# Will this change to a Trainium2 kernel pass its check?

The kernel runs 3 model parts in a row (pythia1b, helium, granmoe) on the 8 cores of one Trainium2 chip. It is written with Tile and Bass and kept as a source tree under src/, which a build step joins into one file. The check builds it, runs it in the instruction-level simulator with the race detector on, and compares the outputs with a reference. The source before the change passes.

## The change

~~~diff
--- a/src/common/order.py
+++ b/src/common/order.py
@@ -25,6 +25,9 @@
     def finish(self, names, *marks):
         for name in names.split():
             self.finished[name] = marks
+    def finish_others(self, mark):
+        rest = [name for name in self.k.a.touched if name not in self.finished and not name.startswith("bank")]
+        self.finish(" ".join(rest), mark)
     def finish_loads(self, names):
         for name in names.split():
             self.finished[name] = self.k.stream.marks(name)
--- a/src/schedule.py
+++ b/src/schedule.py
@@ -41,15 +41,13 @@
     store.decoded(k)
 def finish_first(k, section):
     section.finish("hid_b", k.keys_read)
-    section.finish("h_hid h_root", k.joined[6])
+    section.finish("h_hid h_root h_tmp0 h_tmp1", k.joined[6])
     section.finish("w_o w_down recv_x", k.now("pe"))
     section.finish("h_down", k.now("pe"))
     for bank in k.banks[:4]:
         section.finish(f"bank{bank.number}", *bank.free)
     section.finish("x w_v w_q w_k h_a h_m w_up", k.up_done)
     section.finish("w_gate h_up_lo h_up_hi h_in0 h_in1 recv_b0 recv_b1", k.gate_up_done)
-    section.finish("rows_8 rows_1 row_trig trig_raw rope_tab rope_tmp junk q_t k_t v_r probs probs_t", k.gate_up_done)
-    section.finish("g_wq g_wk g_wv f_tmp send_b h_sq", k.gate_up_done)
     section.finish("recv_early own_early fold_tmp", k.piece_early)
     section.finish("k_past", k.keys_read)
     section.finish("hid_a", k.hid_ready[0, 7])
@@ -63,7 +61,8 @@
     section.finish("g_x g_mix", k.cleared)
     section.finish("x_own", k.small["rest"].now())
     section.finish("rows_2", k.small["biases"].now())
-    section.finish("send_h", k.now("act"))
+    section.finish("send_h send_x", k.now("act"))
+    section.finish_others(k.gate_up_done)
 def forget_first(k):
     k.hid_ready, k.joined = {key: None for key in k.hid_ready}, [None] * 7
     k.mixed = k.folded_early = k.keys_repeated = k.cleared = k.kept = None
~~~

## Review

The change replaces two explicit lists of finish marks in src/schedule.py by a catch-all in src/common/order.py. This read is to show how finished, finish, touched and the marks work in src/common/order.py: what consumes the finished table?

~~~text
$ cat -n src/common/order.py | sed -n '1,80p'
1	from typing import NamedTuple
2	ENGINES = ("pe", "act", "dve", "pool", "sp")
3	class Mark(NamedTuple):
4	    sem: object
5	    value: int
6	    section: str | None
7	class Count:
8	    def __init__(self, k, name, step=1):
9	        self.k, self.sem, self.step, self.value = k, k.tc.alloc_semaphore(name), step, 0
10	    def mark(self, inst):
11	        inst.then_inc(self.sem, self.step)
12	        self.value += self.step
13	        return self.now()
14	    def now(self):
15	        return Mark(self.sem, self.value, self.k.section.name)
16	class Bank:
17	    def __init__(self, number):
18	        self.number, self.free = number, ()
19	class Past(dict):
20	    def __missing__(self, name):
21	        return None
22	class Section:
23	    def __init__(self, k, name, ends):
24	        self.k, self.name, self.ends, self.finished = k, name, ends, {}
25	    def finish(self, names, *marks):
26	        for name in names.split():
27	            self.finished[name] = marks
28	    def finish_loads(self, names):
29	        for name in names.split():
30	            self.finished[name] = self.k.stream.marks(name)
31	    def __enter__(self):
32	        k = self.k
33	        assert k.section is None
34	        k.section, k.seen = self, {}
35	        for count in k.all_counts():
36	            count.value = 0
37	        for bank in k.banks:
38	            bank.free = ()
39	        k.a.touched.clear()
40	        k.loaded = Past()
41	        self.done = {}
42	        k.tc.no_sync_barrier()
43	        self.critical = k.tc.tile_critical(name=self.name, done=self.done)
44	        self.critical.__enter__()
45	        return self
46	    def __exit__(self, kind, value, trace):
47	        k = self.k
48	        if kind is None:
49	            self.list_done()
50	        k.section = None
51	        stop = self.critical.__exit__(kind, value, trace)
52	        if kind is None:
53	            k.tc.no_sync_barrier()
54	        return stop
55	    def list_done(self):
56	        k = self.k
57	        ends = [k.counts[name].now() for name in self.ends if k.counts[name].value]
58	        lists = {(m.sem, m.value): [] for marks in self.finished.values() for m in marks}
59	        free = {f"bank{b.number}": b.free for b in k.banks}
60	        for name in sorted(k.a.touched):
61	            marks = self.finished.get(name) or free.get(name) or ends
62	            for mark in marks:
63	                assert mark.section == self.name, f"{name}: finished at a mark of section {mark.section}"
64	                lists.setdefault((mark.sem, mark.value), []).append(k.a.whole(name))
65	        for c in k.all_counts():
66	            if c.value:
67	                lists.setdefault((c.sem, c.value), [])
68	        self.done.update(lists)
69	def hold(k, engine, marks):
70	    for mark in marks:
71	        if mark is None:
72	            continue
73	        assert mark.section in (None, k.section.name), f"a mark of section {mark.section} is waited for in {k.section.name}"
74	        key = (id(engine), id(mark.sem))
75	        if k.seen.get(key, 0) < mark.value:
76	            engine.wait_ge(mark.sem, mark.value)
77	            k.seen[key] = mark.value
~~~

The read showed that list_done, lines 55 to 68, gives each touched name its finish marks, then its bank's, then the section's ends, and fills the done table of tile_critical. Next is src/schedule.py: which names lack a finish before the change, and where does finish_first stand?

~~~text
$ cat -n src/schedule.py | sed -n '1,80p'
1	from src.common import consts, exchange, store, vectors
2	from src.common.exchange import arrival, row_transfer, sent
3	from src.common.kit import take
4	from src.common.shapes import OWN
5	from src.granmoe import body as g_body
6	from src.granmoe import finish as g_finish
7	from src.granmoe import load as g_load
8	from src.granmoe import prepare
9	from src.granmoe import project
10	from src.helium import body as h_body
11	from src.helium import load as h_load
12	from src.pythia1b import load, norm, prompt, second
13	def run(k):
14	    with k.open("constants", ends=("pool",)):
15	        consts.emit(k)
16	        norm.constants(k)
17	        prepare.constants(k)
18	    with k.open("first") as section:
19	        layer_one(k)
20	        layer_two(k)
21	        finish_first(k, section)
22	        store.rows_landed(k, section, "rows_b")
23	        store.rows_landed(k, section, "rows_early", k.piece_early)
24	    store.prompt_b(k)
25	    store.prompt_early(k)
26	    with k.open("second") as section:
27	        forget_first(k)
28	        end_of_layer_two(k)
29	        layer_three(k)
30	        section.finish("rows_h0", k.pieces_h[0])
31	        section.finish("rows_h1", k.pieces_h[1])
32	        section.finish("g_part recv_z", k.part_z)
33	        section.finish("g_rows", k.residual_kept)
34	        section.finish("rows_late", *k.pieces_late)
35	    stored(k, "rows_h0", store.helium_0)
36	    stored(k, "rows_h1", store.helium_1)
37	    stored(k, "rows_late", store.prompt_late)
38	    with k.open("final"):
39	        g_finish.fold(k, 1)
40	        exchange.all_sent(k)
41	    store.decoded(k)
42	def finish_first(k, section):
43	    section.finish("hid_b", k.keys_read)
44	    section.finish("h_hid h_root", k.joined[6])
45	    section.finish("w_o w_down recv_x", k.now("pe"))
46	    section.finish("h_down", k.now("pe"))
47	    for bank in k.banks[:4]:
48	        section.finish(f"bank{bank.number}", *bank.free)
49	    section.finish("x w_v w_q w_k h_a h_m w_up", k.up_done)
50	    section.finish("w_gate h_up_lo h_up_hi h_in0 h_in1 recv_b0 recv_b1", k.gate_up_done)
51	    section.finish("rows_8 rows_1 row_trig trig_raw rope_tab rope_tmp junk q_t k_t v_r probs probs_t", k.gate_up_done)
52	    section.finish("g_wq g_wk g_wv f_tmp send_b h_sq", k.gate_up_done)
53	    section.finish("recv_early own_early fold_tmp", k.piece_early)
54	    section.finish("k_past", k.keys_read)
55	    section.finish("hid_a", k.hid_ready[0, 7])
56	    section.finish("mix_t", k.mixed)
57	    section.finish("own_b", k.folded_b)
58	    section.finish("f_q f_k f_v", k.weights_folded)
59	    section.finish("keys_t", k.keys_repeated)
60	    section.finish("recv_y0 recv_y1", k.h_in_ready[1, 7])
61	    section.finish("y_last", k.kept)
62	    section.finish("recv_z", k.parts_cleared)
63	    section.finish("g_x g_mix", k.cleared)
64	    section.finish("x_own", k.small["rest"].now())
65	    section.finish("rows_2", k.small["biases"].now())
66	    section.finish("send_h", k.now("act"))
67	def forget_first(k):
68	    k.hid_ready, k.joined = {key: None for key in k.hid_ready}, [None] * 7
69	    k.mixed = k.folded_early = k.keys_repeated = k.cleared = k.kept = None
70	def stored(k, rows, out):
71	    with k.open(rows) as section:
72	        store.rows_landed(k, section, rows)
73	    out(k)
74	def layer_one(k):
75	    for sp_half, act_half in zip(load.prompt(k, 0), load.prompt(k, 1)):
76	        k.stream.load(k.sp, *sp_half)
77	        k.stream.load(k.act, *act_half)
78	    vectors.load_gains(k)
79	    vectors.load_small(k)
80	    k.stream.feed(load.projections(k) + load.up(k) + load.out(k))
~~~

The read showed the finish lists of lines 42 to 66 in src/schedule.py, with run calling rows_landed twice after finish_first. The catch-all hands gate_up_done to other touched names of section first. Next lines of src/schedule.py: where does gate_up_done lie relative to later work in layer_one and layer_two?

~~~text
$ cat -n src/schedule.py | sed -n '80,159p'
80	    k.stream.feed(load.projections(k) + load.up(k) + load.out(k))
81	    vectors.load_own(k)
82	    k.stream.feed(g_load.projections(k) + g_load.keys(k))
83	    prompt.projections(k, prompt.front(k))
84	    k.stream.feed(h_load.gate(k) + h_load.up_low(k), k.k_filled)
85	    prompt.attention_and_up(k)
86	    k.hold(k.pool, k.softmax_done)
87	    project.clear(k)
88	    second.up_first_half(k)
89	    k.stream.feed(h_load.up_high(k), k.up_done)
90	    second.down_second_half(k)
91	    second.turn_keys(k)
92	    k.folded_b = [second.gather_half_b(k, lane) for lane in range(2)][-1]
93	    prepare.repeat_keys(k)
94	    second.down_early(k, range(0, 16, 2))
95	    second.send_early(k)
96	    second.turn_half_b(k, second.RESIDUAL_BANK)
97	    halves = [row_transfer(k.a["piece_b"][:, n, :], k.a["rows_b"][:, n]) for n in range(2)]
98	    exchange.to_root(k, [exchange.Job("rows_b", halves, (*k.pieces_b, arrival(k, "y1")))])
99	    k.stream.feed(h_load.down(k), arrival(k, "y1"), sent(k, "y1"), sent(k, "part_early"))
100	    project.keep_residual(k)
101	    prepare.load_library(k)
102	    h_body.squares(k, 0)
103	    h_body.squares(k, 1)
104	def layer_two(k):
105	    h_body.inputs(k)
106	    exchange.signal(k, "read", k.kept, *k.squared, k.h_in_ready[1, 7])
107	    h_body.gate_and_up(k)
108	    exchange.to_root(k, [from_first_columns(k, "rows_early", k.piece_early, arrival(k, "y1"))])
109	    exchange.signal(k, "gated", k.gate_up_done)
110	    prepare.clear_parts(k)
111	    h_body.down_first(k)
112	    exchange.gather(k, "x", k.a["send_x"], k.a["recv_x"], k.shared, arrival(k, "read"))
113	def end_of_layer_two(k):
114	    k.stream.feed(g_load.values(k) + g_load.output(k), arrival(k, "x"), sent(k, "rows_early"))
115	    take(h_body.down_lane(k, 0))
116	    h_body.send_lane(k, 0)
117	def layer_three(k):
118	    lane_1 = h_body.down_lane(k, 1)
119	    take(lane_1, 2)
120	    g_body.decode(k, lane_1)
121	    second.send_late(k, k.late_parts, arrival(k, "gated"))
122	    g_body.late_rows(k)
123	    z = exchange.Job("z", [(lambda rank: k.a["recv_z"][:, rank, :], k.a["g_part"])], (k.part_z,), from_root=False)
124	    rows = [from_first_columns(k, f"rows_h{n}", k.pieces_h[n]) for n in range(2)]
125	    exchange.to_root(k, [*rows, z, from_first_columns(k, "rows_late", *k.pieces_late)])
126	def from_first_columns(k, rows, *ready):
127	    return exchange.Job(rows, [row_transfer(k.a[rows][:, :OWN], k.a[rows])], ready, from_root=False)
~~~

layer_two, lines 104 to 112 of src/schedule.py, places clear_parts, down_first and the x gather after gate_up_done. The names in the catch-all come from k.a.touched; the places of the tensors are not shown so far. This grep over src/ is to show the lines where tensors are placed: which files hold the tables of places?

~~~text
$ grep -rnE 'send_x|send_h|h_tmp|w_out|h_sq|place\(' src
src/schedule.py:52:    section.finish("g_wq g_wk g_wv f_tmp send_b h_sq", k.gate_up_done)
src/schedule.py:66:    section.finish("send_h", k.now("act"))
src/schedule.py:112:    exchange.gather(k, "x", k.a["send_x"], k.a["recv_x"], k.shared, arrival(k, "read"))
src/build.py:20:    return SRC.parent / (module.replace(".", "/") + ".py")
src/build.py:47:        self.prefix = "" if name == "src.main" else name.removeprefix("src.").replace(".", "_") + "__"
src/build.py:181:    def place(name):
src/build.py:186:                place(x)
src/build.py:191:            place(name)
src/build.py:195:        where.append((len(out), name.replace(".", "/") + ".py"))
src/helium/down.py:20:        k.shared = k.done(name, copy(k.a["send_x"][:, 24 * d : 24 * d + 24], out[:, FIRST:]))
src/helium/down.py:21:    kept = k.done(name, copy(k.a["send_h"][:, d, :], out))
src/helium/body.py:51:    send = exchange.lane_of(k.a["send_h"], lane)
src/helium/norm.py:15:    k.squared += (k.done("act", k.act.activation(k.a["h_sq"][:, lane], k.a[f"recv_y{lane}"], ACT.Square)),)
src/helium/norm.py:17:    lane_0, lane_1 = k.a["h_sq"][:, 0], k.a["h_sq"][:, 1]
src/helium/norm.py:28:        last = k.pe.matmul(out, k.a["ones"], k.a["h_sq"][:, 0, r, :], start=r == 0, stop=r == 1)
src/helium/plan.py:9:    ("h_sq", "act", 21504, (P, 2, 8, HALF), BF16, "gate_up", "gate_up"),
src/helium/plan.py:14:    ("h_tmp0", "act", 33792, (P, 2, HALF), F32, "gate_up", "singles"),
src/helium/plan.py:15:    ("h_tmp1", "act", 35328, (P, 2, HALF), F32, "gate_up", "singles"),
src/helium/plan.py:16:    ("send_h", "act", 21504, (P, TILES, HALF), BF16, "hdown", "decode"),
src/helium/plan.py:17:    ("send_x", "const", 5632, (P, 192), BF16, "hdown", "decode"),
src/helium/gate_up.py:35:    tmp, root = k.a[f"h_tmp{f % 2}"][:rows], k.a["h_root"][:rows].unsqueeze(1).broadcast_to([rows, 2, HALF])
src/helium/gate_up.py:42:    tmp = k.a[f"h_tmp{f % 2}"][: tile_rows(f)]
~~~

The grep showed send_x placed in zone const at 5632. Hazards: send_x released on act marks while another engine or its transfer uses it; names touched after gate_up_done; h_tmp tiles. The grep named src/helium/body.py as user of send_h. This read is to show the order of work in gate_and_up, down_first, down_lane and send_lane: what follows gate_up_done inside section first, and which engine copies into send_x?

~~~text
$ cat -n src/helium/body.py | sed -n '1,70p'
1	from src.common import exchange
2	from src.common.exchange import arrival, sent
3	from src.common.fold import to_rows
4	from src.common.shapes import EARLY, OWN
5	from src.helium import down, gate_up, norm
6	from src.pythia1b import finish
7	DOWN_BANKS = (0, 1, 2, 3)
8	EARLY_BANK, ROOT_BANK = 1, 7
9	LAST_BANK = 7
10	def squares(k, lane):
11	    norm.squares(k, lane, sent(k, "part_b0"), sent(k, "part_b1"))
12	def inputs(k):
13	    k.h_in_ready = {}
14	    for lane in range(2):
15	        norm.scale_input(k, lane)
16	    norm.add_squares(k)
17	def gate_and_up(k):
18	    k.joined, k.gated = [None] * 7, [None] * 7
19	    k.act.preload_act_table_set("natural_log_exp_and_others")
20	    opened = finish.residual(k, "early", EARLY_BANK)
21	    filled = gate_up.together(k, (0, 1, 2))
22	    norm.root(k, ROOT_BANK)
23	    k.act.preload_act_table_set("silu_and_others")
24	    gate_up.scale(k, 0, filled)
25	    gate_up.scale(k, 1, filled)
26	    for f in range(4):
27	        gate_up.join(k, f)
28	        gate_up.scale(k, f + 2, filled if f == 0 else gate_up.single(k, f + 2))
29	        if f == 1:
30	            k.folded_early = finish.fold_early(k, EARLY_BANK, opened)
31	    early_rows(k)
32	    gate_up.join(k, 4)
33	    gate_up.join(k, 5)
34	    gate_up.scale(k, 6, gate_up.single(k, 6))
35	    gate_up.join(k, 6)
36	    k.gate_up_done = k.now("pe")
37	def early_rows(k):
38	    (k.piece_early,) = to_rows(k, k.a["own_early"], [(slice(0, EARLY), k.a["rows_early"][:, :OWN])], EARLY_BANK, ("act",), k.folded_early)
39	def down_first(k):
40	    for d in range(3):
41	        down.product(k, d, DOWN_BANKS[d], range(6))
42	    for d in range(8):
43	        bank = LAST_BANK if d == 7 else DOWN_BANKS[d % 4]
44	        down.keep_part(k, d, bank, down.product(k, d, bank, range(6, 7) if d < 3 else range(7)), "act")
45	def down_lane(k, lane):
46	    for n, d in enumerate(range(8 + lane, 16, 2)):
47	        bank = DOWN_BANKS[n % 4]
48	        down.keep_part(k, d, bank, down.product(k, d, bank, range(7)), "dve" if n % 2 else "act")
49	        yield
50	def send_lane(k, lane):
51	    send = exchange.lane_of(k.a["send_h"], lane)
52	    exchange.scatter(k, f"part_h{lane}", send, k.a[f"recv_h{lane}"], k.now("act"), k.now("dve"), arrival(k, "gated"))
~~~

The grep named src/helium/gate_up.py for h_tmp0 and h_tmp1, whose release moves to joined[6]. This read is to show the engines that write and read them: does joined[6] come after each of those accesses?

~~~text
$ cat -n src/helium/gate_up.py | sed -n '1,60p'
1	from src.common.kit import ACT, ALU
2	from src.common.shapes import HALF
3	from src.helium.config import tile_rows
4	BANKS = (0, 2, 3, 4, 5, 6, 7)
5	def _weights(k, name, i, lane, f):
6	    if name == "w_gate":
7	        block, load = k.a["w_gate"][:, i, :], f"w_gate{i}"
8	    elif i < 6:
9	        block, load = k.a["h_up_lo"][:, i, :], f"h_up_lo{i}"
10	    else:
11	        block, load = k.a["h_up_hi"][:, i - 6, :], f"h_up_hi{i - 6}"
12	    return block.rearrange("p (j c) -> p j c", j=2)[:, lane, 128 * f : 128 * f + tile_rows(f)], k.loaded[load]
13	ORDER = [(lane, i) for lane in range(2) for i in range(6)] + [(lane, i) for i in (6, 7) for lane in range(2)]
14	def _product(k, f, which, lane, i):
15	    w, loaded = _weights(k, ("w_gate", "h_up")[which], i, lane, f)
16	    k.hold(k.pe, k.h_in_ready[lane, i], loaded)
17	    out, first, last = k.a.f32(BANKS[f], tile_rows(f), 2, HALF)[:, which, :], (lane, i) == ORDER[0], (lane, i) == ORDER[-1]
18	    return k.pe.matmul(out, w, k.a[f"h_in{lane}"][:, i, :], start=first and which == 0, stop=last, skip_group_check=True)
19	def together(k, tiles):
20	    for f in tiles:
21	        k.bank(BANKS[f])
22	    for lane, i in ORDER:
23	        for f in tiles:
24	            for which in range(2):
25	                inst = _product(k, f, which, lane, i)
26	    return k.done("pe", inst)
27	def single(k, f):
28	    k.bank(BANKS[f])
29	    for which in range(2):
30	        for lane, i in ORDER:
31	            inst = _product(k, f, which, lane, i)
32	    return k.done("pe", inst)
33	def scale(k, f, filled):
34	    rows = tile_rows(f)
35	    tmp, root = k.a[f"h_tmp{f % 2}"][:rows], k.a["h_root"][:rows].unsqueeze(1).broadcast_to([rows, 2, HALF])
36	    k.hold(k.dve, filled, k.root_ready, k.joined[f - 2] if f > 1 else None)
37	    scaled = k.done("dve", k.dve.tensor_tensor(tmp, k.a.f32(BANKS[f], rows, 2, HALF), root, ALU.mult))
38	    k.release(BANKS[f], scaled)
39	    k.hold(k.act, scaled)
40	    k.gated[f] = k.done("act", k.act.activation(tmp[:, 0, :], tmp[:, 0, :], ACT.Silu))
41	def join(k, f):
42	    tmp = k.a[f"h_tmp{f % 2}"][: tile_rows(f)]
43	    k.hold(k.dve, k.gated[f])
44	    k.joined[f] = k.done("dve", k.dve.tensor_tensor(k.a["h_hid"][: tile_rows(f), f, :], tmp[:, 0, :], tmp[:, 1, :], ALU.mult))
~~~

The grep placed some helium tiles only. This grep over src/ for rows of the placement tables is to show tiles with zone, offset and phases: which tiles lie under const 5632 and which names no explicit list names?

~~~text
$ grep -rnE '^    \("[a-z_0-9]+", "(const|w1)", ' src
src/common/consts.py:9:    ("ident", "const", 1856, (P, P), BF16, "front", "final"),
src/common/consts.py:10:    ("ones", "const", 2112, (P, P), BF16, "front", "final"),
src/common/consts.py:11:    ("causal", "const", 2368, (P, P), BF16, "front", "final"),
src/common/consts.py:12:    ("turn", "const", 2624, (64, 64), BF16, "front", "final"),
src/common/consts.py:13:    ("eps", "const", 2752, (P, 1), F32, "front", "final"),
src/common/consts.py:14:    ("eps_ln", "const", 2784, (P, 1), F32, "front", "final"),
src/pythia1b/plan.py:4:    ("x", "w1", 0, (P, 3, 2048), BF16, "front", "front"),
src/pythia1b/plan.py:5:    ("w_v", "w1", 12288, (P, 2, 2048), BF16, "front", "qk"),
src/pythia1b/plan.py:6:    ("w_q", "w1", 20480, (P, 2, 2048), BF16, "front", "qk"),
src/pythia1b/plan.py:7:    ("w_k", "w1", 28672, (P, 2, 2048), BF16, "front", "qk"),
src/pythia1b/plan.py:8:    ("h_a", "w1", 36864, (P, TILES, T), BF16, "front", "qk"),
src/pythia1b/plan.py:9:    ("h_m", "w1", 49280, (P, TILES, T), BF16, "front", "up"),
src/pythia1b/plan.py:31:    ("send_early", "w1", 56832, (P, TILES, EARLY), BF16, "down_b", "gate_up"),
src/pythia1b/plan.py:33:    ("send_late", "w1", 26624, (P, TILES, LATE), BF16, "hdown", "decode"),
src/pythia1b/plan.py:34:    ("recv_late", "w1", 42496, (P, 8, 2 * LATE), BF16, "hdown", "decode"),
src/pythia1b/plan.py:35:    ("own_b", "const", 4096, (P, 2, HALF), BF16, "down_b", "decode"),
src/pythia1b/plan.py:36:    ("own_early", "const", 4864, (P, 2, EARLY), BF16, "gate_up", "singles"),
src/pythia1b/plan.py:41:    ("rows_late", "w1", 32768, (LATE, 2048), BF16, "hdown", "final"),
src/pythia1b/plan.py:42:    ("gains", "const", 0, (P, 88), F32, "front", "final"),
src/pythia1b/plan.py:43:    ("rows_8", "const", 4096, (9, 1024), BF16, "front", "front"),
src/pythia1b/plan.py:44:    ("rows_1", "const", 352, (4, P), BF16, "front", "front"),
src/pythia1b/plan.py:47:    ("bias", "const", 928, (P, 20), F32, "front", "final"),
src/pythia1b/plan.py:48:    ("stats", "const", 1024, (P, 3, 24), F32, "front", "front"),
src/pythia1b/plan.py:49:    ("moments", "const", 1312, (P, 3, 2), F32, "front", "front"),
src/pythia1b/plan.py:50:    ("norm_scale", "const", 1344, (P, 3), F32, "front", "front"),
src/pythia1b/plan.py:51:    ("act_sums", "const", 1376, (P, 4), F32, "front", "front"),
src/pythia1b/plan.py:52:    ("row_max", "const", 1408, (P, 3, 2), F32, "front", "down_a"),
src/pythia1b/plan.py:53:    ("row_sum", "const", 1440, (P, 3, 2), F32, "front", "down_a"),
src/granmoe/plan.py:8:    ("v_past", "w1", 44544, (ROWS, LANES, SEQS * HEAD), BF16, "hdown", "decode"),
src/granmoe/plan.py:18:    ("recv_z", "w1", 38400, (P, 8, 256), BF16, "hdown", "final"),
src/granmoe/plan.py:19:    ("g_trig", "const", 3264, (P, 2, 32), BF16, "front", "final"),
src/granmoe/plan.py:20:    ("row_trig", "const", 1472, (1, 2, 32), BF16, "front", "front"),
src/granmoe/plan.py:21:    ("parity", "const", 2816, (P, PAIRS, 2, 2), F32, "front", "final"),
src/granmoe/plan.py:22:    ("pick_new", "const", 3008, (NEW + 1, P), BF16, "front", "final"),
src/granmoe/plan.py:23:    ("g_x", "const", 3392, (P, TILES, PADDED), BF16, "up", "decode"),
src/granmoe/plan.py:24:    ("g_sq", "w1", SMALL + 512, (P, TILES, SEQS), BF16, "hdown", "decode"),
src/granmoe/plan.py:25:    ("g_root", "w1", SMALL + 896, (P, SEQS), F32, "hdown", "decode"),
src/granmoe/plan.py:26:    ("g_mask", "w1", SMALL + 992, (P, PAIRS, 2, 2), F32, "hdown", "decode"),
src/granmoe/plan.py:27:    ("g_q", "w1", SMALL + 1184, (P, PAIRS, 2, 2), BF16, "hdown", "decode"),
src/granmoe/plan.py:28:    ("g_ktmp", "w1", SMALL + 1280, (P, PAIRS, 2), F32, "hdown", "decode"),
(56 lines in all)
~~~

The table rows for zones w2, w3 and act are needed beside const and w1. This grep is to show those rows over the whole of src/: which tiles are placed there and in which phases?

~~~text
$ grep -rnE '^    \("[a-z_0-9]+", "(w2|w3|act)", ' src
src/pythia1b/plan.py:10:    ("w_up", "w2", 0, (P, 2, 8192), BF16, "front", "up"),
src/pythia1b/plan.py:11:    ("w_o", "w3", 0, (P, 2, 2048), BF16, "front", "decode"),
src/pythia1b/plan.py:12:    ("w_down", "w3", 8192, (P, 8, 2048), BF16, "front", "decode"),
src/pythia1b/plan.py:13:    ("hid_b", "act", 0, (P, 8, HALF), BF16, "attend", "down_b"),
src/pythia1b/plan.py:14:    ("hid_a", "act", 3072, (P, 8, HALF), BF16, "up", "decode"),
src/pythia1b/plan.py:15:    ("q_t", "act", 6144, (P, 2, T), BF16, "qk", "attend"),
src/pythia1b/plan.py:16:    ("k_t", "act", 7680, (P, 2, T), BF16, "qk", "attend"),
src/pythia1b/plan.py:17:    ("trig_raw", "act", 9216, (32, 2, T // 32, 32), BF16, "front", "qk"),
src/pythia1b/plan.py:18:    ("junk", "act", 12288, (P, 2048), BF16, "front", "front"),
src/pythia1b/plan.py:19:    ("v_r", "act", 13824, (P, 3, OWN), BF16, "qk", "attend"),
src/pythia1b/plan.py:20:    ("probs", "act", 11520, (P, 3, T), BF16, "attend", "attend"),
src/pythia1b/plan.py:21:    ("probs_t", "act", 9216, (P, 3, T), BF16, "attend", "attend"),
src/pythia1b/plan.py:22:    ("mix_t", "act", 15360, (P, 2, T), BF16, "attend", "decode"),
src/pythia1b/plan.py:23:    ("rope_tab", "act", 16896, (64, 2, T), BF16, "front", "attend"),
src/pythia1b/plan.py:24:    ("rope_tmp", "act", 18432, (64, 2, T), F32, "attend", "attend"),
src/pythia1b/plan.py:25:    ("x_own", "act", 66176, (P, 3, OWN), BF16, "front", "decode"),
src/pythia1b/plan.py:26:    ("send_b", "act", 21504, (P, TILES, HALF), BF16, "down_b", "down_a"),
src/pythia1b/plan.py:27:    ("recv_b0", "act", 27648, (P, 8, HALF), BF16, "front", "down_a"),
src/pythia1b/plan.py:28:    ("recv_b1", "act", 30720, (P, 8, HALF), BF16, "front", "down_a"),
src/pythia1b/plan.py:29:    ("recv_y0", "act", 6144, (P, 8, HALF), BF16, "down_b", "gate_up"),
src/pythia1b/plan.py:30:    ("recv_y1", "act", 9216, (P, 8, HALF), BF16, "down_b", "gate_up"),
src/pythia1b/plan.py:32:    ("recv_early", "act", 16896, (P, 8, 2 * EARLY), BF16, "down_b", "singles"),
src/pythia1b/plan.py:37:    ("fold_tmp", "act", 12288, (P, 2, 2 * EARLY), F32, "down_b", "decode"),
src/pythia1b/plan.py:38:    ("piece_b", "act", 67712, (96, 2, OWN), BF16, "down_a", "gate_up"),
src/pythia1b/plan.py:39:    ("rows_b", "act", 36864, (96, 2, 2048), BF16, "down_a", "singles"),
src/pythia1b/plan.py:40:    ("rows_early", "act", 45056, (P, 2048), BF16, "gate_up", "singles"),
src/pythia1b/plan.py:45:    ("rows_2", "act", 68736, (15, OWN), BF16, "front", "decode"),
src/pythia1b/plan.py:46:    ("pick_biases", "act", 69248, (3, P), BF16, "front", "decode"),
src/granmoe/plan.py:6:    ("k_past", "act", 36864, (ROWS, SEQS, LANES * HEAD), BF16, "front", "down_b"),
src/granmoe/plan.py:7:    ("v_stage", "act", 36864, (ROWS, SEQS, LANES * HEAD), BF16, "hdown", "decode"),
src/granmoe/plan.py:9:    ("g_wq", "act", 49152, (P, TILES, 2 * HEAD), BF16, "front", "up"),
src/granmoe/plan.py:10:    ("g_wk", "act", 51200, (P, TILES, HEAD), BF16, "front", "up"),
src/granmoe/plan.py:11:    ("g_wv", "act", 52224, (P, TILES, HEAD), BF16, "front", "up"),
src/granmoe/plan.py:12:    ("f_tmp", "act", 53248, (P, 2, TILES * HEAD), F32, "front", "up"),
src/granmoe/plan.py:13:    ("g_wo", "w2", 28672, (P, 2, 1024), BF16, "hdown", "final"),
src/granmoe/plan.py:14:    ("keys_t", "act", 49152, (P, PAIRS, COLUMNS), BF16, "down_b", "decode"),
src/granmoe/plan.py:15:    ("f_q", "act", 57984, (P, TILES, 2, 2 * HEAD), BF16, "front", "decode"),
src/granmoe/plan.py:16:    ("f_k", "act", 62080, (P, TILES, 2 * HEAD), BF16, "front", "decode"),
src/granmoe/plan.py:17:    ("f_v", "act", 64128, (P, TILES, 2 * HEAD), BF16, "front", "decode"),
src/helium/plan.py:8:    ("h_down", "w2", 0, (P, 7, 2048), BF16, "down_b", "hdown"),
(52 lines in all)
~~~

The reads showed gate_up_done set at src/helium/body.py line 36 from the pe count, send_x copied on act in down_first (body.py line 44, down.py line 20) and h_tmp read last by join on dve. The table shows send_early at w1 56832, a touched name of no list. A new hazard is its transfer against gate_up_done. In src/common/kit.py, which counts are default ends?

~~~text
$ cat -n src/common/kit.py | sed -n '1,80p'
1	from itertools import islice
2	from concourse import mybir
3	from src.common.order import ENGINES, Bank, Count, Section, hold
4	from src.common.stream import Stream
5	ALU = mybir.AluOpType
6	ACT = mybir.ActivationFunctionType
7	class Kit:
8	    def __init__(self, tc, arena, ins, outs):
9	        self.tc, self.nc, self.a, self.ins, self.outs = tc, tc.nc, arena, ins, outs
10	        self.pe, self.act, self.dve = tc.nc.tensor, tc.nc.scalar, tc.nc.vector
11	        self.pool, self.sp = tc.nc.gpsimd, tc.nc.sync
12	        self.counts = {name: Count(self, "count_" + name) for name in ENGINES}
13	        self.banks = [Bank(b) for b in range(8)]
14	        self.section, self.seen = None, {}
15	        self.stream = Stream(self)
16	        self.small = {name: Count(self, "small_" + name, step=16) for name in ("gains", "trig", "biases", "rest")}
17	        self.loaded, self.ports, self.squared = {}, {}, ()
18	    def all_counts(self):
19	        return [*self.counts.values(), *self.stream.slots, *self.small.values()]
20	    def open(self, name, ends=("pe", "act", "dve")):
21	        return Section(self, name, ends)
22	    def hold(self, engine, *marks):
23	        hold(self, engine, marks)
24	    def done(self, engine, inst):
25	        return self.counts[engine].mark(inst)
26	    def settle(self, engine, inst):
27	        mark = self.done(engine, inst)
28	        self.hold(getattr(self, engine), mark)
29	        return mark
30	    def now(self, engine):
31	        return self.counts[engine].now()
32	    def bank(self, number):
33	        self.hold(self.pe, *self.banks[number].free)
34	        self.banks[number].free = ()
35	    def release(self, number, *marks):
36	        self.banks[number].free += marks
37	def take(steps, n=99):
38	    for _ in islice(steps, n):
39	        pass
~~~

The default ends are pe, act and dve. The table rows under granmoe use the name SMALL, whose value was not printed. This read of src/granmoe/plan.py is to show it and the remaining rows: which tiles of phases hdown to decode lie over w1 56832 and the other catch-all names?

~~~text
$ cat -n src/granmoe/plan.py | sed -n '1,60p'
1	from src.common.arena import BF16, F32
2	from src.common.shapes import P
3	from src.granmoe.config import COLUMNS, HEAD, LANES, NEW, PADDED, PAIRS, ROWS, SEQS, TILES
4	SMALL = 8192
5	BUFFERS = [
6	    ("k_past", "act", 36864, (ROWS, SEQS, LANES * HEAD), BF16, "front", "down_b"),
7	    ("v_stage", "act", 36864, (ROWS, SEQS, LANES * HEAD), BF16, "hdown", "decode"),
8	    ("v_past", "w1", 44544, (ROWS, LANES, SEQS * HEAD), BF16, "hdown", "decode"),
9	    ("g_wq", "act", 49152, (P, TILES, 2 * HEAD), BF16, "front", "up"),
10	    ("g_wk", "act", 51200, (P, TILES, HEAD), BF16, "front", "up"),
11	    ("g_wv", "act", 52224, (P, TILES, HEAD), BF16, "front", "up"),
12	    ("f_tmp", "act", 53248, (P, 2, TILES * HEAD), F32, "front", "up"),
13	    ("g_wo", "w2", 28672, (P, 2, 1024), BF16, "hdown", "final"),
14	    ("keys_t", "act", 49152, (P, PAIRS, COLUMNS), BF16, "down_b", "decode"),
15	    ("f_q", "act", 57984, (P, TILES, 2, 2 * HEAD), BF16, "front", "decode"),
16	    ("f_k", "act", 62080, (P, TILES, 2 * HEAD), BF16, "front", "decode"),
17	    ("f_v", "act", 64128, (P, TILES, 2 * HEAD), BF16, "front", "decode"),
18	    ("recv_z", "w1", 38400, (P, 8, 256), BF16, "hdown", "final"),
19	    ("g_trig", "const", 3264, (P, 2, 32), BF16, "front", "final"),
20	    ("row_trig", "const", 1472, (1, 2, 32), BF16, "front", "front"),
21	    ("parity", "const", 2816, (P, PAIRS, 2, 2), F32, "front", "final"),
22	    ("pick_new", "const", 3008, (NEW + 1, P), BF16, "front", "final"),
23	    ("g_x", "const", 3392, (P, TILES, PADDED), BF16, "up", "decode"),
24	    ("g_sq", "w1", SMALL + 512, (P, TILES, SEQS), BF16, "hdown", "decode"),
25	    ("g_root", "w1", SMALL + 896, (P, SEQS), F32, "hdown", "decode"),
26	    ("g_mask", "w1", SMALL + 992, (P, PAIRS, 2, 2), F32, "hdown", "decode"),
27	    ("g_q", "w1", SMALL + 1184, (P, PAIRS, 2, 2), BF16, "hdown", "decode"),
28	    ("g_ktmp", "w1", SMALL + 1280, (P, PAIRS, 2), F32, "hdown", "decode"),
29	    ("g_v", "w1", SMALL + 1376, (P, SEQS), F32, "hdown", "decode"),
30	    ("g_top", "w1", SMALL + 1472, (P, 2, 48), F32, "hdown", "decode"),
31	    ("g_diff", "w1", SMALL + 1856, (P, LANES, 48), F32, "hdown", "decode"),
32	    ("g_p", "w1", SMALL + 2624, (P, LANES, 48), BF16, "hdown", "decode"),
33	    ("g_tmp", "w1", SMALL + 3008, (P, 3, 48), F32, "hdown", "decode"),
34	    ("g_mix", "const", 3904, (P, 16, 2, 2), BF16, "up", "decode"),
35	    ("g_part", "w1", SMALL + 3584, (P, 256), BF16, "hdown", "final"),
36	    ("g_rows", "w1", SMALL + 4096, (P, 256), F32, "hdown", "final"),
37	    ("g_out", "w1", SMALL + 5120, (P, 256), BF16, "hdown", "final"),
38	]
~~~

Most helium rows of the zones were cut from the two greps of the tables. This read of src/helium/plan.py is to show the full list: which helium tiles share bytes with send_x at const 5632, with send_early, or with piece_b?

~~~text
$ cat -n src/helium/plan.py | sed -n '1,40p'
1	from src.common.arena import BF16, F32
2	from src.common.shapes import HALF, P, TILES
3	from src.helium.config import HIDDEN
4	BUFFERS = [
5	    ("w_gate", "w1", 0, (P, 8, 2 * HIDDEN), BF16, "attend", "singles"),
6	    ("h_up_lo", "w1", 28160, (P, 6, 2 * HIDDEN), BF16, "attend", "singles"),
7	    ("h_up_hi", "w1", 49280, (P, 2, 2 * HIDDEN), BF16, "down_b", "singles"),
8	    ("h_down", "w2", 0, (P, 7, 2048), BF16, "down_b", "hdown"),
9	    ("h_sq", "act", 21504, (P, 2, 8, HALF), BF16, "gate_up", "gate_up"),
10	    ("h_in0", "act", 27648, (P, 8, HALF), BF16, "gate_up", "singles"),
11	    ("h_in1", "act", 30720, (P, 8, HALF), BF16, "gate_up", "singles"),
12	    ("h_hid", "act", 0, (P, 7, HALF), BF16, "gate_up", "hdown"),
13	    ("h_root", "act", 14336, (P, HALF), F32, "gate_up", "singles"),
14	    ("h_tmp0", "act", 33792, (P, 2, HALF), F32, "gate_up", "singles"),
15	    ("h_tmp1", "act", 35328, (P, 2, HALF), F32, "gate_up", "singles"),
16	    ("send_h", "act", 21504, (P, TILES, HALF), BF16, "hdown", "decode"),
17	    ("send_x", "const", 5632, (P, 192), BF16, "hdown", "decode"),
18	    ("recv_h0", "act", 27648, (P, 8, HALF), BF16, "hdown", "decode"),
19	    ("recv_h1", "act", 30720, (P, 8, HALF), BF16, "hdown", "decode"),
20	    ("recv_x", "act", 6144, (P, 8, 192), BF16, "hdown", "decode"),
21	    ("y_last", "const", 6016, (P, 2, 4, 24), BF16, "gate_up", "decode"),
22	    ("own_h", "act", 14336, (P, 2, HALF), BF16, "decode", "decode"),
23	    ("rows_h0", "w1", 0, (96, 2048), BF16, "hdown", "final"),
24	    ("rows_h1", "w1", 4096, (96, 2048), BF16, "hdown", "final"),
25	]
~~~

send_early abuts v_past. The phase spans leave h_tmp, send_early and piece_b bytes to no later tile. The read of src/common/store.py is to show rows_landed and the stores between sections: which finish marks override the catch-all for rows_b and rows_early?

~~~text
$ cat -n src/common/store.py | sed -n '1,45p'
1	from src.common.exchange import arrival
2	from src.common.shapes import EARLY, HALF
3	from src.granmoe.config import PADDED, SEQS
4	def rows_landed(k, section, rows, *more):
5	    k.hold(k.sp, arrival(k, rows), *more)
6	    k.sp.clobber_nop([k.sp.lower_ap(k.a[rows])])
7	    section.finish(rows, k.done("sp", k.sp.nop()))
8	def _rows(k, out, rows):
9	    k.sp.dma_start(out=out, in_=rows, cond=k.is_root)
10	def prompt_b(k):
11	    _rows(k, k.outs[0][HALF:, :].rearrange("(n p) d -> p n d", p=96), k.a["rows_b"])
12	def prompt_early(k):
13	    _rows(k, k.outs[0][:EARLY, :], k.a["rows_early"])
14	def prompt_late(k):
15	    _rows(k, k.outs[0][EARLY:HALF, :], k.a["rows_late"])
16	def helium_0(k):
17	    _rows(k, k.outs[1][:96, :], k.a["rows_h0"])
18	def helium_1(k):
19	    _rows(k, k.outs[1][96:, :], k.a["rows_h1"])
20	def decoded(k):
21	    for i in range(4):
22	        (k.act, k.sp)[i % 2].dma_start(out=k.outs[2][:, 256 * i : 256 * i + 256], in_=k.a["g_out"][PADDED * i : PADDED * i + SEQS, :])
~~~

The last read showed that rows_landed overrides rows_b and rows_early. An early mark falls on no tile whose bytes the tables pass on later. What stays open: truth of marks for the sends, whose tiles likely nobody overwrites. Does the changed kernel pass the check?

## Verdict

1. Names of section first with neither a finish nor free marks of a bank used the ends pe, act and dve (kit.py 20, order.py 57 to 61). They now get gate_up_done, a pe mark (body.py 36); h_tmp0 and h_tmp1 get joined[6], send_x the final act count. The removed lists carried gate_up_done already. Banks are excluded; rows_landed later overrides rows_b and rows_early (store.py 7).
2. h_tmp: join 6 on dve follows scale and Silu of each tile through holds (gate_up.py 36 to 44), so joined[6] is true.
3. send_x: act writes it (body.py 44, down.py 20); the gather holds k.shared (schedule.py 112). Neither old ends nor the act mark cover the transfer's end; no placed tile of later phases shares the bytes.
4. send_early and piece_b are read by sends. v_past ends at 44544 + 12288 = 56832, where send_early starts; x_own and rows_2 enclose piece_b through shared phases.
5. Final counts stay listed (order.py 65 to 67). The heaviest risk, an early mark on reused bytes, likely does not fire. Marks that some masking wait hid remain slightly open.

Forecast: passes.

## The check

~~~text
tile_stack_pythia1b_helium_granmoe.py: 42 modules, 1695 lines
Relative error of output 0 in the simulator: 4.123e-03
Relative error of output 1 in the simulator: 4.885e-03
Relative error of output 2 in the simulator: 4.939e-03
1 passed
~~~

## What the pass rests on

The check passed with no race. The choice on which the catch-all's safety rests most is likely its exclusion of bank names: bank 7 is read by act for d equal 7 after gate_up_done (body.py lines 43 and 44). This read of src/granmoe/body.py is to show which banks pe writes in section second, and after which holds.

~~~text
$ cat -n src/granmoe/body.py | sed -n '1,60p'
1	from src.common.fold import to_rows
2	from src.common.kit import take
3	from src.common.shapes import OWN
4	from src.common.warm import warm_wide
5	from src.granmoe import attend, finish, prepare, project
6	from src.helium import body as h_body
7	from src.helium import finish as h_finish
8	from src.pythia1b import finish as p_finish
9	from src.pythia1b import second
10	FILL = 2
11	def decode(k, lane_1):
12	    k.act.preload_act_table_set("natural_log_exp_and_others")
13	    late, lane_0 = second.down_late(k, (0, 1, 2, 3)), h_finish.fold_on_dve(k, 0)
14	    values = prepare.sort_values(k)
15	    squared = project.inputs(k, 6)
16	    take(lane_1)
17	    h_body.send_lane(k, 1)
18	    project.root(k, 4, squared)
19	    projected = project.products(k, 5)
20	    take(late, FILL)
21	    project.keep(k, 5, projected)
22	    take(values, 2)
23	    scored = attend.scores(k, 4)
24	    powers = attend.powers(k, 4, attend.top(k, 4, scored))
25	    take(late)
26	    k.late_parts = k.now("act")
27	    take(values)
28	    take(lane_0)
29	    folded = h_finish.fold(k, 1, 0)
30	    attend.sums(k, (6, 5), powers)
31	    halves = [(slice(96 * n, 96 * n + 96), k.a[f"rows_h{n}"][:, :OWN]) for n in range(2)]
32	    k.pieces_h = to_rows(k, k.a["own_h"], halves, 2, ("act", "dve"), folded, k.folded_h)
33	    mixed = attend.mix(k, 1)
34	    k.part_z = attend.output(k, 4, mixed)
35	    finish.residual(k, 6)
36	def late_rows(k):
37	    p_finish.open_late(k, (5, 0))
38	    warm_wide(k, 6, 3, k.a["w_down"][:, 0, :512])
39	    k.pieces_late = p_finish.rows_late(k, (5, 0))
~~~

Bank numbers in section second may be constants in several files. This grep over src/ is to show each bank constant: does any name bank 7 for work after down_first?

~~~text
$ grep -rnE 'BANKS? *=|_BANK\b|, 7\)|\(7, |bank *= *[0-9]' src
src/schedule.py:95:    second.turn_half_b(k, second.RESIDUAL_BANK)
src/common/warm.py:2:def warm(k, count, bank=0):
src/common/arena.py:9:BANKS = 8
src/pythia1b/project.py:5:Q_BANK, K_BANK = 2, 4
src/pythia1b/project.py:30:        k.q_made[e] = k.done("act", k.act.activation(k.a["q_t"][:, e, :], k.a.f32(Q_BANK + e, P, T), ACT.Identity, bias=bias, scale=1.0))
src/pythia1b/project.py:31:        k.release(Q_BANK + e, k.q_made[e])
src/pythia1b/project.py:33:        k.k_made[e] = k.done("dve", k.dve.tensor_scalar(k.a["k_t"][:, e, :], k.a.f32(K_BANK + e, P, T), bias, None, ALU.add))
src/pythia1b/project.py:34:        k.release(K_BANK + e, k.k_made[e])
src/pythia1b/prompt.py:5:UP_BANKS = (6, 6, 7, 7, 0, 2, 3, 0)
src/pythia1b/prompt.py:37:            last = project.channels(k, "w_q", d, project.Q_BANK)
src/pythia1b/prompt.py:40:            last = project.channels(k, "w_k", d, project.K_BANK)
src/pythia1b/prompt.py:48:    filled, slow = {}, mlp.up_slowly(k, 1, (6, 7))
src/pythia1b/prompt.py:66:    copied = [attend.transpose(k, m, (1, 6, 7)[m], divided[-1]) for m in range(3)]
src/pythia1b/second.py:7:RESIDUAL_BANK = 1
src/pythia1b/second.py:8:KEY_BANKS = (0, 2, 3, 4)
src/pythia1b/second.py:24:            k.opened_b = finish.residual(k, "b", RESIDUAL_BANK)
src/pythia1b/second.py:33:    folded = finish.fold_b(k, lane, RESIDUAL_BANK, k.opened_b)
src/helium/body.py:7:DOWN_BANKS = (0, 1, 2, 3)
src/helium/body.py:8:EARLY_BANK, ROOT_BANK = 1, 7
src/helium/body.py:9:LAST_BANK = 7
src/helium/body.py:20:    opened = finish.residual(k, "early", EARLY_BANK)
src/helium/body.py:22:    norm.root(k, ROOT_BANK)
src/helium/body.py:30:            k.folded_early = finish.fold_early(k, EARLY_BANK, opened)
src/helium/body.py:38:    (k.piece_early,) = to_rows(k, k.a["own_early"], [(slice(0, EARLY), k.a["rows_early"][:, :OWN])], EARLY_BANK, ("act",), k.folded_early)
src/helium/body.py:43:        bank = LAST_BANK if d == 7 else DOWN_BANKS[d % 4]
src/helium/body.py:44:        down.keep_part(k, d, bank, down.product(k, d, bank, range(6, 7) if d < 3 else range(7)), "act")
src/helium/gate_up.py:4:BANKS = (0, 2, 3, 4, 5, 6, 7)
src/helium/gate_up.py:13:ORDER = [(lane, i) for lane in range(2) for i in range(6)] + [(lane, i) for i in (6, 7) for lane in range(2)]
~~~

The grep showed no literal bank 7 for work after down_first, while down_lane puts d equal 8 and 9 into bank 0 by DOWN_BANKS (body.py lines 7 and 45 to 48). Banks 0 to 3 have explicit marks from finish_first (schedule.py lines 47 and 48), and the catch-all skips names already in finished. Does giving banks gate_up_done instead make the check fail?

finish_others skips names already in finished and, by a second test, bank names; finish_first lists banks 0 to 3 before it, so the first test already leaves them the act copy marks of down_first. k.bank cannot guard the section edge, since entry empties bank.free (order.py line 38). With gate_up_done instead, the pe product d equal 8 of section second opens bank 0 without a wait for the act copy d equal 4 of section first, which reads that bank. It should fail as a data race between pe and act in PSUM.

~~~diff
--- a/src/common/order.py
+++ b/src/common/order.py
@@ -26,7 +26,7 @@
         for name in names.split():
             self.finished[name] = marks
     def finish_others(self, mark):
-        rest = [name for name in self.k.a.touched if name not in self.finished and not name.startswith("bank")]
+        rest = [name for name in self.k.a.touched if name not in self.finished or name.startswith("bank")]
         self.finish(" ".join(rest), mark)
     def finish_loads(self, names):
         for name in names.split():
~~~

Data race: the race detector should stop the run with RaceCondition on a PSUM bank of 0 to 3, likely bank 0, between a pe matmul of section second and the act copy of section first.

~~~text
tile_stack_pythia1b_helium_granmoe.py: 42 modules, 1695 lines
E   concourse.bass_interp.WorkerRaceCondition: Worker process crashed during simulation: 2 (exit code 1), 3 (exit code 1), 4 (exit code 1), 5 (exit code 1), 6 (exit code 1), 7 (exit code 1), 8 (exit code 1)
E   Worker 2 raised bass_rust.PsumBankConflict: PSUM bank conflict (core 1): PE WRITE(bank0) and the earlier Activation READ(bank0) both use PSUM bank 0, partitions 0-31, and nothing orders them: the earlier instruction is Activation instruction #119 and engine PE is only synchronized with Activation instructions through #115. Two engines may not access one 2048-byte PSUM bank within the same 32-partition quadrant at the same time, reads included and whether or not their bytes overlap (here partitions 0-127 on Activation and 0-127 on PE): the bank is one single-ported RAM per partition and the hardware does not arbitrate. On trn2 the NEFF runs to completion and NRT reports TRAINIUM_NC_ERROR_TYPE_PSUM_COLLISION (NRT_EXEC_COMPLETED_WITH_ERR, code 1004), a colliding read can return corrupted data and a colliding Activation or DVE write is mostly dropped; measured for every pairing of a PE write, an Activation read or write and a DVE read or write in one block, clean across quadrants and across banks. Order the two with a semaphore wait, or put them on different banks. (neuron-cc's sched
E   Prior Instruction I-3807 : ACT TensorCopy out=[dt.bfloat16@timed_kernel/send_h_3777_set+768:[[3072, 128], [1, 192]]] in=[dt.float32@bank0_set:[[512, 128], [1, 192]]]  update:S[count_act]++1 layer=timed_kernel
E   Current Instruction I-3894 :  PE Matmult wait:S[count_pe]>=105 out=[dt.float32@bank0_set:[[512, 128], [1, 192]]] in=[dt.bfloat16@timed_kernel/h_hid_2861_set:[[1344, 128], [1, 192]], dt.bfloat16@timed_kernel/h_down_2649_set+1024:[[14336, 128], [2, 128]]] start_tensor_calc=True stop_tensor_calc=False tile_size=(128, 128) tile_position=(0, 0)  layer=timed_kernel
E   Prior READ AP: PhysicalAccessPattern(ap=[[512, 128], [1, 192]], offset=0, dtype=dt.float32, dynamic_ap_info=None, memref='bank0', memsetref='bank0_set', shape_register=None, bass_ap=None)
E   Current WRITE AP: PhysicalAccessPattern(ap=[[512, 128], [1, 192]], offset=0, dtype=dt.float32, dynamic_ap_info=None, memref='bank0', memsetref='bank0_set', shape_register=None, bass_ap=None)
E   Prior Instruction Traceback:
E     File "test_sim_stack_pythia1b_helium_granmoe.py", line 1161, in test_tile_stack_pythia1b_helium_granmoe
E       _rtest()
E     File "test_sim_stack_pythia1b_helium_granmoe.py", line 867, in test_tile_stack_pythia1b_helium_granmoe
E       _ret = tile_stack_pythia1b_helium_granmoe_kernel(tc, ins, outs)
E     File "src/main.py:23, in tile_stack_pythia1b_helium_granmoe_kernel
E       schedule__run(k)
E     File "src/schedule.py:20, in schedule__run
E       schedule__layer_two(k)
E     File "src/schedule.py:110, in schedule__layer_two
E       helium_body__down_first(k)
E     File "src/helium/body.py:44, in helium_body__down_first
E       helium_down__keep_part(k, d, bank, helium_down__product(k, d, bank, range(6, 7) if d < 3 else range(7)), "act")
E     File "src/helium/down.py:21, in helium_down__keep_part
E       kept = k.done(name, copy(k.a["send_h"][:, d, :], out))
E   Current Instruction Traceback:
E     File "test_sim_stack_pythia1b_helium_granmoe.py", line 1161, in test_tile_stack_pythia1b_helium_granmoe
E       _rtest()
E     File "test_sim_stack_pythia1b_helium_granmoe.py", line 867, in test_tile_stack_pythia1b_helium_granmoe
E       _ret = tile_stack_pythia1b_helium_granmoe_kernel(tc, ins, outs)
E     File "src/main.py:23, in tile_stack_pythia1b_helium_granmoe_kernel
E       schedule__run(k)
E     File "src/schedule.py:28, in schedule__run
E       schedule__end_of_layer_two(k)
E     File "src/schedule.py:114, in schedule__end_of_layer_two
E       common_kit__take(helium_body__down_lane(k, 0))
E     File "src/common/kit.py:38, in common_kit__take
E       for _ in common_kit__islice(steps, n):
E     File "src/helium/body.py:48, in helium_body__down_lane
E       helium_down__keep_part(k, d, bank, helium_down__product(k, d, bank, range(7)), "dve" if n % 2 else "act")
E     File "src/helium/down.py:13, in helium_down__product
E       last = k.pe.matmul(out, cols, k.a["h_hid"][:rows, f, :], start=f == 0, stop=f == helium_config__HID_TILES - 1)
E   (The other workers' errors are in this exception's `raised`, and on stderr.)
1 failed
~~~

## Why

finish_first lists banks 0 to 3 with their bank.free marks before finish_others runs, and finish_others in src/common/order.py skips names already in finished, so the change leaves those marks as they were; it passed. The patch gave every touched bank name gate_up_done, a pe count taken before down_first. That run ended with PsumBankConflict on worker 2: on bank 0, nothing ordered the pe matmul of down_lane in section second after the act copy at src/helium/down.py line 21 in section first. The runs do not isolate the bank-name test, the other banks, or the new marks of the tiles, such as h_tmp0, send_x, send_early and piece_b. In these runs, bank 0 held where its finish mark counted the act copy that last read it in section first, and failed where the mark was the earlier gate_up_done.

Read before the verdict: src/common/order.py:1-80, src/schedule.py:1-80, src/schedule.py:80-159, src/helium/body.py:1-70, src/helium/gate_up.py:1-60, src/common/kit.py:1-80, src/granmoe/plan.py:1-60, src/helium/plan.py:1-40, src/common/store.py:1-45.
